# Will this change to a Trainium2 kernel pass its check?

The kernel runs 3 model parts in a row (vith, stable3, phimoe) on the 8 cores of one Trainium2 chip. It is written with Tile and Bass and kept as a source tree under src/, which a build step joins into one file. The check builds it, runs it in the instruction-level simulator with the race detector on, and compares the outputs with a reference. The source before the change passes.

## The change

~~~diff
--- a/src/common/norm.py
+++ b/src/common/norm.py
@@ -1,4 +1,4 @@
-from src.common.types import EPS, OP
+from src.common.types import FN, OP
 def part(k, n, x, rows, width, quarters):
     w = width // 4
     for i in quarters:
@@ -23,4 +23,14 @@
     mv = k.t.mv[rows, n % 3]
     k.dve.wait_ge(k.s.n_rs, n + 1)
     k.dve.tensor_scalar(out, x, mv[:, 0:1], mv[:, 2:3], OP.subtract, OP.mult).then_inc(k.s.n_xn, 1)
+def shift(k, n):
+    s, mv = k.s, k.t.mv[:, n % 3]
+    k.pool.tensor_scalar(mv[:, 5:6], mv[:, 0:1], -1.0, None, OP.mult).then_inc(s.n_sh, 1)
+    k.pool.wait_ge(s.n_rs, n + 1)
+    k.pool.wait_ge(s.n_sh, 1)
+    k.pool.tensor_tensor(mv[:, 4:5], mv[:, 5:6], mv[:, 2:3], OP.mult).then_inc(s.n_sh, 1)
+def center_act(k, n, x, rows, out):
+    mv = k.t.mv[rows, n % 3]
+    k.act.wait_ge(k.s.n_sh, 2)
+    k.act.activation(out, x, FN.Identity, scale=mv[:, 2:3], bias=mv[:, 4:5]).then_inc(k.s.n_xn, 1)
 
--- a/src/common/sems.py
+++ b/src/common/sems.py
@@ -4,7 +4,7 @@
     "mark_v", "mark_f", "mark_s",
     "cst", "cst_d",
     "colf", "wsc", "wsv", "wup",
-    "n_st", "n_ag", "n_sd", "n_rs", "n_xn",
+    "n_st", "n_ag", "n_sd", "n_rs", "n_sh", "n_xn",
     "rv",
     "cb_a", "cb_d",
     "rp",
--- a/src/phimoe/finish.py
+++ b/src/phimoe/finish.py
@@ -1,8 +1,7 @@
 from src.common.exchange import GAIN, push, to_first
 from src.common.types import OP
 from src.phimoe.config import ROWS
-def send_input(k, after_a):
-    k.pool.wait_ge(k.s.a_free, after_a)
+def send_input(k):
     for h in range(2):
         dst, src = k.t.res[:, :, h * 128 : h * 128 + 128], k.t.y1[ROWS, h * 1024 : h * 1024 + 1024]
         push(k, dst, src, k.s.r_res, k.s.t_y, rearrange="R (i p) (S n) -> S (R p) i n", sizes={"i": 2, "S": 8})
--- a/src/phimoe/load.py
+++ b/src/phimoe/load.py
@@ -1,6 +1,6 @@
 import concourse.bass as bass
 from src.common.exchange import GAIN, PAIR_GAIN, SENT
-from src.common.stream import load
+from src.common.stream import N, load
 from src.phimoe import experts
 from src.phimoe.config import PIECES
 from src.phimoe.plan import FIRST, MIDDLE, MIDDLE_B
@@ -47,6 +47,8 @@
     for i, arrived in enumerate((k.s.r_h, k.s.r_h1)):
         k.sp.wait_ge(arrived, PAIR_GAIN)
         load(k, f"hall{i}", t.hall[:, i], k.hall[:, i, :], window=8)
+    for n in (N["hall0"], N["hall1"]):
+        k.sp.wait_ge(k.s.ld[n % 16], 16 * (n // 16 + 1))
     for h in range(2):
         cols = slice(h * 1024, h * 1024 + 1024)
         load(k, f"dn02{h}", t.w_dn_a1[:, 0, cols], w[0, 256:384, cols], window=8)
--- a/src/phimoe/norm.py
+++ b/src/phimoe/norm.py
@@ -1,15 +1,16 @@
 from src.common import norm
 from src.common.exchange import SENT, push
 from src.phimoe.config import ROWS
-def part(k, n, after_a, quarters):
-    k.dve.wait_ge(k.s.a_free, after_a)
+def part(k, n, quarters):
     return norm.part(k, n, k.t.y1[ROWS, :2048], ROWS, 2048, quarters)
 def root(k, n, after_a):
-    norm.root(k, n, ROWS, part(k, n, after_a, range(2, 4)))
+    k.dve.wait_ge(k.s.a_free, after_a)
+    norm.root(k, n, ROWS, part(k, n, range(2, 4)))
+    norm.shift(k, n)
 def send(k, n):
     for sem in (k.s.t_p1, k.s.t_p2):
-        k.dve.wait_ge(sem, 2 * SENT)
-    norm.center(k, n, k.t.y1[ROWS, :2048], ROWS, k.t.h[ROWS, :])
+        k.act.wait_ge(sem, 2 * SENT)
+    norm.center_act(k, n, k.t.y1[ROWS, :2048], ROWS, k.t.h[ROWS, :])
     k.pool.wait_ge(k.s.n_xn, n + 1)
     for i, recv in enumerate((k.s.r_h, k.s.r_h1)):
         push(k, k.hall[:, i, :], k.t.h[32 + 16 * i : 48 + 16 * i, :], recv, k.s.t_h, repeat="R p n -> S (R p) n")
--- a/src/stable3/finish.py
+++ b/src/stable3/finish.py
@@ -1,21 +1,23 @@
 from src.common.exchange import GAIN, credit, to_first
 from src.common.fold import chunk, sums
 from src.stable3.out_proj import arrived
-def fold_rows(k, h, a):
-    s, T, pe, act, rows, slot = k.s, k.t, k.pe, k.act, slice(32, 64), k.pa[a % 2]
+def fold_rows(k, h, n):
+    s, T, pe, rows = k.s, k.t, k.pe, slice(32, 64)
+    eng, copy, free, full, ring = ((k.dve, k.dve.tensor_copy, s.d_free, s.d_full, k.pd), (k.act, k.act.copy, s.a_free, s.a_full, k.pa))[h]
+    slot = ring[n % 2]
     for i in range(2):
         pe.wait_ge(arrived(k, i)[h], GAIN)
-    pe.wait_ge(s.a_free, max(a - 1, 0))
+    pe.wait_ge(free, max(n - 1, 0))
     sums(k, slot, T.inbox3, 1280 * h, 320, last=False)
     for c in range(4):
         op = pe.matmul(slot[chunk(c), 0, :320], T.eye[:96, rows], T.y0[:, 320 * c : 320 * c + 320], start=False, stop=True)
-    op.then_inc(s.a_full, 1)
-    act.wait_ge(s.a_full, a + 1)
+    op.then_inc(full, 1)
+    eng.wait_ge(full, n + 1)
     for c in range(4):
         lo = 1280 * h + 320 * c
-        op = act.copy(T.y1[rows, lo : lo + 320], slot[chunk(c), 0, :320])
-    op.then_inc(s.a_free, 1)
-    return a + 1
+        op = copy(T.y1[rows, lo : lo + 320], slot[chunk(c), 0, :320])
+    op.then_inc(free, 1)
+    return n + 1
 def fold_tile(k, i, a):
     s, T, pe, act, slot = k.s, k.t, k.pe, k.act, k.pa[a % 2]
     pe.wait_ge(s.a_free, max(a - 1, 0))
@@ -29,11 +31,11 @@
     act.wait_ge(s.a_full, a + 1)
     act.copy(T.y1b[:, i], slot[:, :, :320]).then_inc(s.a_free, 1)
     return a + 1
-def give_credit(k, after_a):
+def give_credit(k, after_a, after_d):
     k.pool.wait_ge(k.s.a_free, after_a)
+    k.pool.wait_ge(k.s.d_free, after_d)
     credit(k, k.s.cr2)
-def send_rows(k, y1, after_a):
-    k.pool.wait_ge(k.s.a_free, after_a)
+def send_rows(k, y1):
     dst = y1[:, :].rearrange("(i r p) n -> r i p n", i=2, r=8)
     for rank, send in to_first(k):
         send(dst[rank], k.t.y1[32:64, :], k.s.r_y10, k.s.t_y)
--- a/src/stable3/order.py
+++ b/src/stable3/order.py
@@ -63,8 +63,8 @@
     a, d = also("last", a, d)
     for c in range(4):
         a, d = chunk(k, u, c, a, d, flipped, c % 2)
-    if t == 0:
-        qkv.order_tokens(k, 1)
+        if t == 0 and c == 1:
+            qkv.order_tokens(k, 1)
     return a, d
 def first(k, a, d, y0):
     def second_rows(a, d):
@@ -76,30 +76,31 @@
     def third_rows(a, d):
         return a, vith_order.fold(k, 2, d)
     phimoe_load.middle_b(k)
-    a, d = pair(k, 0, a, d, v=second_rows, scores=second_columns, last=third_rows)
+    a, d = pair(k, 0, a, d, v=second_rows, weights=second_columns, last=third_rows)
     phimoe_load.late_b(k, d)
     phimoe_load.late_a0(k)
     vith_finish.send_rows(k, y0, (2, 0), d)
     return a, d
 def second(k, a, d, y1):
     rows = []
-    def fold(a, d):
-        a = finish.fold_rows(k, len(rows), a)
+    def fold_low(a, d):
+        d = finish.fold_rows(k, 0, d)
+        phimoe_norm.part(k, 9, range(2))
+        return a, d
+    def fold_high(a, d):
+        a = finish.fold_rows(k, 1, a)
         rows.append(a)
-        if len(rows) == 1:
-            phimoe_norm.part(k, 9, a, range(2))
-        else:
-            finish.give_credit(k, a)
-            phimoe_finish.send_input(k, a)
-            finish.send_rows(k, y1, a)
+        finish.give_credit(k, a, d)
+        phimoe_finish.send_input(k)
+        finish.send_rows(k, y1)
         return a, d
     def norm(a, d):
-        phimoe_norm.root(k, 9, rows[1])
+        phimoe_norm.root(k, 9, rows[0])
         return a, d
     def send(a, d):
         phimoe_norm.send(k, 9)
         return a, d
     def backs(a, d):
         return a, route.backs(k, d)
-    return pair(k, 2, a, d, v=fold, qk=fold, weights=norm, maxima=send, last=backs)
+    return pair(k, 2, a, d, v=fold_low, qk=fold_high, weights=norm, maxima=send, last=backs)
 
~~~

## Review

The diff adds shift and center_act in src/common/norm.py, which write columns 4 and 5 of the mv tile from the pool engine and read column 4 on the activation engine. Which columns of mv and which semaphores do the neighbouring functions part and root already write, and which engine writes the mean in column 0?

~~~text
$ cat -n src/common/norm.py | sed -n '1,40p'
1	from src.common.types import EPS, OP
2	def part(k, n, x, rows, width, quarters):
3	    w = width // 4
4	    for i in quarters:
5	        op = k.dve.bn_stats(k.t.st[rows, n % 3, i, :], x[:, i * w : (i + 1) * w])
6	    return op
7	def whole(k, n, x, rows):
8	    for i, cols in enumerate((slice(0, 512), slice(512, 1024), slice(1024, 1280))):
9	        op = k.dve.bn_stats(k.t.st[rows, n % 3, i, :], x[:, cols])
10	    return op
11	def root(k, n, rows, last, pieces=4):
12	    s, dve = k.s, k.dve
13	    st, mv = k.t.st[rows, n % 3, :pieces], k.t.mv[rows, n % 3]
14	    last.then_inc(s.n_st, 1)
15	    dve.wait_ge(s.n_st, n + 1)
16	    dve.bn_aggr(mv[:, 0:2], st[:]).then_inc(s.n_ag, 1)
17	    k.pool.wait_ge(s.n_ag, n + 1)
18	    mv = k.t.mv[:, n % 3]
19	    k.pool.tensor_tensor(mv[:, 3:4], mv[:, 1:2], k.t.eps[:, 0:1], OP.add).then_inc(s.n_sd, 1)
20	    k.pool.wait_ge(s.n_sd, n + 1)
21	    k.pool.tensor_tensor(mv[:, 2:3], mv[:, 3:4], k.t.eps[:, 1:2], OP.pow).then_inc(s.n_rs, 1)
22	def center(k, n, x, rows, out):
23	    mv = k.t.mv[rows, n % 3]
24	    k.dve.wait_ge(k.s.n_rs, n + 1)
25	    k.dve.tensor_scalar(out, x, mv[:, 0:1], mv[:, 2:3], OP.subtract, OP.mult).then_inc(k.s.n_xn, 1)
~~~

Root writes columns 0 to 1 on dve for its rows, and pool writes columns 3 and 2 over all rows; no line there goes beyond column 3. Shift in the diff uses columns 4 and 5 and the new semaphore n_sh. Where is mv allocated, how wide is it, who initialises it, and what other lines name mv, FN.Identity or the n_xn semaphore?

~~~text
$ grep -rnE '\bmv\b|FN\b|n_xn|n_rs|\bst\b|a_free, max|eps\b' src
src/stable3/order.py:3:from src.common.types import FN
src/stable3/order.py:36:        warm.table(k, FN.Exp)
src/stable3/finish.py:8:    pe.wait_ge(s.a_free, max(a - 1, 0))
src/stable3/finish.py:21:    pe.wait_ge(s.a_free, max(a - 1, 0))
src/stable3/weights.py:3:from src.common.types import FN, OP
src/stable3/weights.py:14:    act.activation(tmp, T.raw3[:, :, 0, j, :], FN.Copy, scale=col(k, "g_s", j)).then_inc(s.cb_a, 1)
src/stable3/weights.py:27:    pe.wait_ge(s.a_free, max(a - 1, 0))
src/stable3/out_proj.py:8:    pe.wait_ge(s.a_free, max(a - 1, 0))
src/stable3/qkv.py:70:    k.pe.wait_ge(s.a_free, max(a - 1, 0))
src/common/norm.py:5:        op = k.dve.bn_stats(k.t.st[rows, n % 3, i, :], x[:, i * w : (i + 1) * w])
src/common/norm.py:9:        op = k.dve.bn_stats(k.t.st[rows, n % 3, i, :], x[:, cols])
src/common/norm.py:13:    st, mv = k.t.st[rows, n % 3, :pieces], k.t.mv[rows, n % 3]
src/common/norm.py:16:    dve.bn_aggr(mv[:, 0:2], st[:]).then_inc(s.n_ag, 1)
src/common/norm.py:18:    mv = k.t.mv[:, n % 3]
src/common/norm.py:19:    k.pool.tensor_tensor(mv[:, 3:4], mv[:, 1:2], k.t.eps[:, 0:1], OP.add).then_inc(s.n_sd, 1)
src/common/norm.py:21:    k.pool.tensor_tensor(mv[:, 2:3], mv[:, 3:4], k.t.eps[:, 1:2], OP.pow).then_inc(s.n_rs, 1)
src/common/norm.py:23:    mv = k.t.mv[rows, n % 3]
src/common/norm.py:24:    k.dve.wait_ge(k.s.n_rs, n + 1)
src/common/norm.py:25:    k.dve.tensor_scalar(out, x, mv[:, 0:1], mv[:, 2:3], OP.subtract, OP.mult).then_inc(k.s.n_xn, 1)
src/common/warm.py:12:    k.act.activation(k.t.mv[:, 0, 7:8], k.t.eps[:, 0:1], fn)
src/common/sections.py:3:        "eye low lowT one_row sel sel2 cols colf eps st mv rcp upper one_all zero b_qkv row_qkv bcol_a hT xn w_raw w_qkv xs qk v "
src/common/sections.py:9:        "eye low lowT sel eps st mv rcp x1 inbox y0 n1 nT row3 rows4 w3 alln hn w_o3 w_upm cs sn P3a0 P3a1 P3b0 P3b1 part3 "
src/common/sections.py:13:        "eye low lowT sel eps st mv rcp y0 row3 rows4 w3 hn w_o3 cs sn P3a0 P3a1 P3b0 P3b1 part3 y1 qkT3 qk3 v3 mix3 inbox3 "
src/common/consts.py:13:    "eps": (1888, (128, 2), F32, 0, 8),
src/common/consts.py:14:    "st": (1920, (128, 3, 4, 6), F32, 0, 8),
src/common/consts.py:15:    "mv": (2208, (128, 3, 8), F32, 0, 8),
src/common/consts.py:33:    dve.memset(t.eps[:, 0:1], EPS)
src/common/consts.py:34:    dve.memset(t.eps[:, 1:2], -0.5)
src/common/sems.py:7:    "n_st", "n_ag", "n_sd", "n_rs", "n_xn",
src/common/types.py:3:FN, OP, AX = mybir.ActivationFunctionType, mybir.AluOpType, mybir.AxisListType
src/common/softmax.py:1:from src.common.types import FN, OP, SCALE
src/common/softmax.py:24:    k.pe.wait_ge(s.a_free, max(a - 1, 0))
src/common/softmax.py:28:        op = k.act.activation(out, scores, FN.Exp, scale=SCALE)
src/vith/norm2.py:18:    pool.wait_ge(s.n_xn, n + 1)
src/vith/norm2.py:22:    pe.wait_ge(s.n_xn, n + 1)
src/vith/norm2.py:24:    pe.wait_ge(s.a_free, max(a - 1, 0))
src/vith/norm2.py:36:    k.pool.wait_ge(s.n_xn, n + 1)
src/vith/mlp.py:4:from src.common.types import FN
src/vith/mlp.py:19:    pe.wait_ge(s.a_free, max(a - 1, 0))
src/vith/mlp.py:27:    k.act.activation(hidden(k, g)[:, f, cols], ps, FN.Gelu_apprx_tanh, bias=col(k, "b_up", f)).then_inc(s.a_free, 1)
(58 lines in all)
~~~

The mv tile is (128, 3, 8) at offset 2208 in src/common/consts.py line 15, so columns 4 and 5 lie inside it, and src/common/warm.py line 12 uses column 7. The result is cut at 40 lines, so it may not show every user of n_xn, and the lines shown hold no initialiser of mv. The order hunk gives hook v to fold_low; what order do pair's hooks and the a and d counts take?

~~~text
$ cat -n src/stable3/order.py | sed -n '1,80p'
1	from src.common import warm
2	from src.common.exchange import SENT
3	from src.common.types import FN
4	from src.phimoe import finish as phimoe_finish
5	from src.phimoe import load as phimoe_load
6	from src.phimoe import norm as phimoe_norm
7	from src.phimoe import route
8	from src.stable3 import attend, finish, out_proj, qkv
9	from src.vith import finish as vith_finish
10	from src.vith import order as vith_order
11	def chunk(k, i, c, a, d, held, ring):
12	    n = out_proj.project(k, i, c, (a, d)[ring], held, ring)
13	    a, d = (a, n) if ring else (n, d)
14	    if c % 2:
15	        out_proj.send(k, i, c // 2, a, d)
16	    return a, d
17	def scores(k, i, a, d, cols):
18	    for b in range(2):
19	        d = attend.row_max(k, i, b, d, cols)
20	    return d
21	def weights(k, i, a, lifted):
22	    for b in range(2):
23	        a = attend.weights(k, i, b, a, lifted)
24	    return a
25	def pair(k, t, a, d, **extra):
26	    u = t + 1
27	    def also(place, a, d):
28	        return extra[place](a, d) if place in extra else (a, d)
29	    a = rows = qkv.project(k, "qk", t, a)
30	    qkv.rotate(k, t, rows)
31	    d = qkv.project(k, "v", t, d, by=k.dve)
32	    a, d = also("v", a, d)
33	    qkv.project(k, "qk", u, a + 1, range(5))
34	    cols = qkv.columns(k, t, a)
35	    if t == 0:
36	        warm.table(k, FN.Exp)
37	    a = rows = qkv.project(k, "qk", u, a + 1, range(5, 10))
38	    a, d = also("qk", a, d)
39	    qkv.rotate(k, u, rows)
40	    d = scored = scores(k, t, a, d, cols)
41	    a, d = also("scores", a, d)
42	    a = qkv.project(k, "v", u, a)
43	    if t == 2:
44	        phimoe_load.late(k, a)
45	    a = cols = qkv.columns(k, u, a)
46	    d = lifted = attend.lift_tile(k, t, d, scored)
47	    a = weighed = weights(k, t, a, lifted)
48	    a, d = also("weights", a, d)
49	    d = attend.row_max(k, u, 0, d, cols)
50	    a, d = also("maxima", a, d)
51	    d = scored = attend.row_max(k, u, 1, d, cols)
52	    d = mixed = attend.values(k, t, d, weighed)
53	    d = lifted = attend.lift_tile(k, u, d, scored)
54	    a = flipped = out_proj.flip_mix(k, t, a, mixed)
55	    if t == 0:
56	        k.act.wait_ge(k.s.t_p0, 2 * SENT)
57	    a = weighed = weights(k, u, a, lifted)
58	    for c, ring in enumerate((1, 0, 1)):
59	        a, d = chunk(k, t, c, a, d, flipped, ring)
60	    d = mixed = attend.values(k, u, d, weighed)
61	    a, d = chunk(k, t, 3, a, d, flipped, 0)
62	    a = flipped = out_proj.flip_mix(k, u, a, mixed)
63	    a, d = also("last", a, d)
64	    for c in range(4):
65	        a, d = chunk(k, u, c, a, d, flipped, c % 2)
66	    if t == 0:
67	        qkv.order_tokens(k, 1)
68	    return a, d
69	def first(k, a, d, y0):
70	    def second_rows(a, d):
71	        d = vith_order.fold(k, 1, d)
72	        vith_finish.norm_group(k, 8, 1, d)
73	        return a, d
74	    def second_columns(a, d):
75	        return a, vith_finish.flip_group(k, 8, 1, d)
76	    def third_rows(a, d):
77	        return a, vith_order.fold(k, 2, d)
78	    phimoe_load.middle_b(k)
79	    a, d = pair(k, 0, a, d, v=second_rows, scores=second_columns, last=third_rows)
80	    phimoe_load.late_b(k, d)
~~~

Lines 29 to 33 show hook v runs after the v projection on ring d; the second function lies past line 80. In the new order fold_low copies into y1 on dve and part reads y1 by bn_stats on dve with its a_free wait removed, so nothing in the diff waits between them. Does the documentation require a semaphore between dependent instructions of one engine?

~~~text
$ grep -rnE 'same.engine|own (write|result|output)|pipelin|program order|in.order|race detector|back.to.back' docs
(library or docs, not printed)
~~~

Yes in part: docs/trainium-docs/engines/02-vector-engine.md lines 313 to 354 say the drain that follows a Vector instruction is no guarantee for a dependent read on the same engine, and that some instructions are held until the earlier ones finish. Open hazard one is y1, copied by fold_low then read by bn_stats. Under what rule is a second Vector instruction held?

~~~text
$ cat -n docs/trainium-docs/engines/02-vector-engine.md | sed -n '311,366p'
(library or docs, not printed)
~~~

For two measured pairs of consecutive dependent DVE instructions with no semaphore between them, that page reports stale reads by the second, under the default relaxed ordering mode on trn2. A semaphore, which raw code has to write itself, one DVE instruction in between or forced strict ordering removed them. The lines read do not show how the race detector judges the pair. Which library files implement that detector, and how do they order two instructions of one engine?

~~~text
$ grep -rnE '[Rr]ace.?[Dd]etect|same.engine|detect_race' lib/concourse
(library or docs, not printed)
~~~

The result points to lib/concourse/race_detector.pyi, class RaceDetector at line 112; the listed lines do not show the rule for one engine. The y1 hazard turns on that rule. What do the stub's class and method texts say about the ordering of an engine's own instructions, such as per-engine clocks or in-order completion?

~~~text
$ cat -n lib/concourse/race_detector.pyi | sed -n '108,187p'
(library or docs, not printed)
~~~

Lines 108 to 187 of the stub did not show the rule for one engine. The pair still to decide is the dve copy of y1 and the bn_stats read. Do the other places where dve writes through ring d and dve then reads wait on d_free, and is the kernel body inside tile_critical, where Tile adds no waits between the instructions of the body?

~~~text
$ grep -rnE 'dve\.wait_ge\(.*d_free|tile_critical|norm\.(part|whole|root|center)|\bdve *=|by=k\.dve|TileContext' src
src/stable3/order.py:31:    d = qkv.project(k, "v", t, d, by=k.dve)
src/stable3/order.py:90:            phimoe_norm.part(k, 9, a, range(2))
src/stable3/order.py:97:        phimoe_norm.root(k, 9, rows[1])
src/stable3/weights.py:5:    s, T, act, dve = k.s, k.t, k.act, k.dve
src/stable3/qkv.py:55:    s, T, dve = k.s, k.t, k.dve
src/schedule.py:28:    with tc.tile_critical(name="vith", done=done):
src/schedule.py:36:    with tc.tile_critical(name="first", done=done):
src/schedule.py:42:    with tc.tile_critical(name="second", done=done):
src/schedule.py:49:    with tc.tile_critical(name="third", done=done):
src/common/norm.py:12:    s, dve = k.s, k.dve
src/common/consts.py:43:    t, s, dve = k.t, k.s, k.dve
src/common/softmax.py:32:    s, dve = k.s, k.dve
src/vith/norm2.py:10:    k.dve.wait_ge(k.s.d_free, after_d)
src/vith/norm2.py:11:    return norm.part(k, n, k.t.x1[:], ROWS, 1280, range(cols.start // 320, cols.stop // 320))
src/vith/norm2.py:13:    norm.root(k, n, ROWS, last)
src/vith/norm2.py:14:    norm.center(k, n, k.t.x1[:], ROWS, k.t.h2[:])
src/vith/finish.py:28:    k.dve.wait_ge(k.s.d_free, after_d)
src/vith/finish.py:30:    norm.root(k, n, rows, norm.whole(k, n, x, rows), 3)
src/vith/finish.py:31:    norm.center(k, n, x, rows, out)
src/vith/embed.py:11:            last = norm.part(k, t, k.t.xs[:, t], ROWS, 1280, range(2 * n, 2 * n + 2))
src/vith/embed.py:13:            last = norm.whole(k, t, k.t.xs[:, t], ROWS)
src/vith/embed.py:14:    norm.root(k, t, ROWS, last, 3 + (t == 0))
src/vith/embed.py:17:    norm.center(k, t, k.t.xs[:, t], ROWS, k.t.xn[:, t % 2])
src/vith/prep.py:43:    s, T, pe, dve = k.s, k.t, k.pe, k.dve
src/phimoe/experts.py:88:    s, T, pe, dve = k.s, k.t, k.pe, k.dve
src/phimoe/norm.py:6:    return norm.part(k, n, k.t.y1[ROWS, :2048], ROWS, 2048, quarters)
src/phimoe/norm.py:8:    norm.root(k, n, ROWS, part(k, n, after_a, range(2, 4)))
src/phimoe/norm.py:12:    norm.center(k, n, k.t.y1[ROWS, :2048], ROWS, k.t.h[ROWS, :])
src/phimoe/route.py:5:    s, T, dve = k.s, k.t, k.dve
src/phimoe/route.py:8:    dve.wait_ge(s.d_free, after_d)
src/phimoe/route.py:15:    s, T, pe, dve = k.s, k.t, k.pe, k.dve
src/phimoe/route.py:38:    dve.wait_ge(s.d_free, d + 1)
src/phimoe/route.py:42:    T, dve = k.t, k.dve
src/phimoe/route.py:52:    s, T, pe, dve = k.s, k.t, k.pe, k.dve
src/phimoe/route.py:66:    s, T, pe, dve = k.s, k.t, k.pe, k.dve
src/phimoe/finish.py:15:    s, T, pe, dve = k.s, k.t, k.pe, k.dve
~~~

The listing shows dve waits on d_free in src/vith/norm2.py line 10, src/vith/finish.py line 28 and src/phimoe/route.py lines 8 and 38, and tile_critical wraps the sections in src/schedule.py, so the y1 pair counts as unguarded. An earlier hang could still preempt it: what does order_tokens, moved before chunks 2 and 3, wait for, and what is v projection's dve tail?

~~~text
$ cat -n src/stable3/qkv.py | sed -n '1,80p'
1	from src.common.exchange import GAIN
2	from src.common.flip import blocks
3	from src.common.stream import N
4	from src.common.types import I32, ONE, OP
5	from src.stable3.config import HEADS, KT
6	def order_tokens(k, g):
7	    s, T = k.s, k.t
8	    k.pool.wait_ge((s.r_n1, s.r_n2)[g], GAIN)
9	    for t in range(2 * g, 2 * g + 2):
10	        src = T.alln[:, g, :, :, t % 2 * 16 : t % 2 * 16 + 16].rearrange("p r j q -> p j r q")
11	        k.pool.tensor_copy(T.hn[:, :, t * 128 : t * 128 + 128].rearrange("p j (r q) -> p j r q", r=8), src).then_inc(s.hn, 1)
12	def prepare(k, after_a):
13	    T, pool = k.t, k.pool
14	    pool.memset(T.mix3[:, :, 320:], 0.0)
15	    for n in ("cos", "sin"):
16	        pool.wait_ge(k.s.ld[N[n] % 16], 16 * (N[n] // 16 + 1))
17	    for h in range(2):
18	        half = slice(h * 10, h * 10 + 10)
19	        pool.tensor_copy(T.cs[:, :, half], T.angles[:, 0])
20	        pool.tensor_scalar(T.sn[:, :, half], T.angles[:, 1], 2.0 * h - 1.0, None, OP.mult)
21	    pool.wait_ge(k.s.a_full, after_a)
22	    pool.memset(T.v3[:, :, :, 80:81], 1.0)
23	    pool.memset(T.qk3[:, :, :HEADS, 80:82].bitcast(I32), 0)
24	    pool.memset(T.qk3[:, :, HEADS:, 80:82].bitcast(I32), ONE)
25	    pool.memset(T.qk3[:, :, :, 82:].bitcast(I32), 0).then_inc(k.s.cst_d, 1)
26	def project(k, part, t, n, js=range(KT), by=None):
27	    s, T, pe, act = k.s, k.t, k.pe, by or k.act
28	    free, full, ring = (s.d_free, s.d_full, k.pd) if by else (s.a_free, s.a_full, k.pa)
29	    slot, parts = ring[n % 2], {"qk": (0, 1), "v": (2,)}[part]
30	    if js[0] == 0:
31	        pe.wait_ge(s.hn, t + 1)
32	        pe.wait_ge(s.cb_d, 10)
33	        pe.wait_ge(free, max(n - 1, 0))
34	    for j in js:
35	        tokens = T.hn[:, j, t * 128 : t * 128 + 128]
36	        for u, x in enumerate(parts):
37	            pe.matmul(slot[:, u, :320], tokens, T.w3[:, j, x], start=j == 0, stop=False)
38	    if js[-1] < KT - 1:
39	        return n
40	    for u, x in enumerate(parts):
41	        op = pe.matmul(slot[:, u, :320], T.rows4[:], T.row3[:, :, x * 160 : x * 160 + 160], start=False, stop=True)
42	    op.then_inc(full, 1)
43	    act.wait_ge(s.cst_d, 3)
44	    act.wait_ge(full, n + 1)
45	    heads = slot[:, : len(parts), :320].rearrange("p s (h e) -> p s h e", e=80)
46	    if part == "v":
47	        (act.tensor_copy if by else act.copy)(T.v3[:, t, :, :80], heads[:, 0]).then_inc(free, 1)
48	    else:
49	        act.wait_ge(s.rp, 2 * max(t - 1, 0))
50	        rot, rest = (x.rearrange("p (s h) e -> p s h e", s=2) for x in (T.rot[:, t % 2], T.qk3[:, t]))
51	        act.copy(rot, heads[:, :, :, :20])
52	        act.copy(rest[:, :, :, 20:80], heads[:, :, :, 20:]).then_inc(s.a_free, 1)
53	    return n + 1
54	def rotate(k, t, after_a):
55	    s, T, dve = k.s, k.t, k.dve
56	    cs, sn = (x[:, t, :].unsqueeze(1).to_broadcast([128, 8, 20]) for x in (T.cs, T.sn))
57	    rot, turn = T.rot[:, t % 2], T.turn
58	    dve.wait_ge(s.cst_d, 3)
59	    dve.wait_ge(s.a_free, after_a)
60	    dve.wait_ge(s.rp, 2 * t)
61	    dve.tensor_tensor(turn[:, 0], rot, cs, OP.mult)
62	    dve.tensor_tensor(turn[:, 1, :, :10], rot[:, :, 10:], sn[:, :, :10], OP.mult)
63	    dve.tensor_tensor(turn[:, 1, :, 10:], rot[:, :, :10], sn[:, :, 10:], OP.mult).then_inc(s.rp, 1)
64	    dve.wait_ge(s.rp, 2 * t + 1)
65	    dve.tensor_tensor(T.qk3[:, t, :, :20], turn[:, 0], turn[:, 1], OP.add).then_inc(s.rp, 1)
66	def columns(k, t, a):
67	    s, T = k.s, k.t
68	    out = blocks(k.pa[a % 2], 8, 128)
69	    k.pe.wait_ge(s.rp, 2 * t + 2)
70	    k.pe.wait_ge(s.a_free, max(a - 1, 0))
71	    for i in range(8):
72	        op = k.pe.transpose(out[:, i, :], T.qk3[:, t, i, :], T.eye[:])
73	    op.then_inc(s.a_full, 1)
74	    k.act.wait_ge(s.a_full, a + 1)
75	    k.act.copy(T.qkT3[:, :, t * 128 : t * 128 + 128], out).then_inc(s.a_free, 1)
76	    return a + 1
~~~

Order_tokens waits on pool for r_n2 to reach GAIN; the moved call stands in front of the last out_proj.send. The v projection ends in a dve copy to v3, and rotate waits on rp between its own dve steps. Does norm_group or flip_group in src/vith/finish.py send r_n2 before that point, and how does it guard dve reads behind a fold?

~~~text
$ cat -n src/vith/finish.py | sed -n '1,64p'
1	from src.common import norm
2	from src.common.exchange import GAIN, credit, push, to_first
3	from src.common.flip import blocks, flip
4	from src.common.fold import fold
5	from src.vith.config import GROUPS
6	def fold_group(k, g, d):
7	    s, T = k.s, k.t
8	    u = GROUPS[g]
9	    rows = slice(32 * u, 32 * u + 32)
10	    k.pe.wait_ge(s.cst_d, 2)
11	    k.dve.wait_ge(s.xo, 2)
12	    add, out = (lambda c, x=x: x[rows, 320 * c : 320 * c + 320] for x in (T.x1, T.y0))
13	    sel = T.sel if g else T.sel2
14	    return fold(k, d, T.inbox[:, 1 - g % 2], 0, 320, (s.r_in0, s.r_in1)[g % 2], 2 * GAIN * (g // 2 + 1), add, out, sel)
15	def give_credit(k, g, after_d):
16	    k.pool.wait_ge(k.s.d_free, after_d)
17	    if g == 0:
18	        credit(k, k.s.cr0)
19	def send_rows(k, y0, us, after_d):
20	    k.pool.wait_ge(k.s.d_free, after_d)
21	    for rank, send in to_first(k):
22	        for u in us:
23	            dst = y0[u][:, :].rearrange("(i r p) n -> r i p n", r=8, p=16)
24	            send(dst[rank], k.t.y0[32 * u : 32 * u + 32, :], (k.s.r_y00, k.s.r_y01, k.s.r_y02)[u], k.s.t_y)
25	def norm_group(k, n, g, after_d):
26	    u = GROUPS[g]
27	    rows = slice(32 * u, 32 * u + 32)
28	    k.dve.wait_ge(k.s.d_free, after_d)
29	    x, out = k.t.y0[rows, :], k.t.n1[rows, :]
30	    norm.root(k, n, rows, norm.whole(k, n, x, rows), 3)
31	    norm.center(k, n, x, rows, out)
32	def flip_group(k, n, g, d):
33	    s, T, u = k.s, k.t, GROUPS[g]
34	    rows = slice(32 * u, 32 * u + 32)
35	    out = blocks(k.pd[d % 2], 10, 32)
36	    k.pe.wait_ge(s.n_xn, n + 1)
37	    k.pe.wait_ge(s.d_free, max(d - 1, 0))
38	    flip(k, out, T.n1[:], rows, range(10), 10).then_inc(s.d_full, 1)
39	    k.dve.wait_ge(s.d_full, d + 1)
40	    k.dve.tensor_copy(T.nT[:, g], out).then_inc(s.d_free, 1)
41	    k.pool.wait_ge(s.d_free, d + 1)
42	    push(k, T.alln[:, g], T.nT[:, g], (s.r_n1, s.r_n2)[g], s.t_n, repeat="R p j n -> S p R j n")
43	    return d + 1
~~~

Norm_group waits on d_free at line 28 before its dve reads of y0, which fold_low's part lacks, and flip_group pushes r_n2 on pool at line 42, in hook weights ahead of the moved order_tokens, so no self-block shows there. In src/phimoe/load.py, do the added sp waits on hall0 and hall1 stand behind anything that only a later sp load could release?

~~~text
$ cat -n src/phimoe/load.py | sed -n '1,66p'
1	import concourse.bass as bass
2	from src.common.exchange import GAIN, PAIR_GAIN, SENT
3	from src.common.stream import load
4	from src.phimoe import experts
5	from src.phimoe.config import PIECES
6	from src.phimoe.plan import FIRST, MIDDLE, MIDDLE_B
7	from src.vith.load import column
8	def early(k):
9	    column(k, "g_p", k.ins["phimoe_g_m"])
10	    column(k, "b_p", k.ins["phimoe_b_m"])
11	    gates = k.ins["phimoe_gates"].rearrange("(i p) x -> p i x", p=128)
12	    load(k, "gates", k.t.gates[:], gates[:, :, bass.ds(k.pid * 2, 2)])
13	    load(k, "gates_all", k.t.gates_all[:], gates)
14	def piece(k, n, x, i, window):
15	    T, m = k.t, 16 // PIECES
16	    w = k.ins[f"phimoe_w_{n}"][x].rearrange("(p j) n -> p j n", p=128)[:, m * i : m * i + m]
17	    load(k, f"{n}{x}{i}", experts.block(k, n, x, slice(m * i, m * i + m)), w, window=window)
18	def first(k, after_d):
19	    k.sp.wait_ge(k.s.d_full, after_d)
20	    k.sp.wait_ge(k.s.r_h22, GAIN)
21	    for name in FIRST:
22	        piece(k, "gate", int(name[4]), int(name[5]), 4)
23	def middle(k, after_a):
24	    k.sp.wait_ge(k.s.a_free, after_a)
25	    k.sp.wait_ge(k.s.cb_d, 10)
26	    k.sp.wait_ge(k.s.r_in0, 2 * GAIN)
27	    for name in MIDDLE:
28	        piece(k, name[:-2], int(name[-2]), int(name[-1]), 5)
29	def middle_b(k):
30	    k.sp.wait_ge(k.s.r_n1, GAIN)
31	    for name in MIDDLE_B:
32	        piece(k, "up", int(name[2]), int(name[3]), 5)
33	def late_a0(k):
34	    k.sp.wait_ge(k.s.hn, 4)
35	    for j in range(2):
36	        load(k, f"dn0{j}", k.t.w_dn_a0[:, j], k.ins["phimoe_w_down"][0, j * 128 : j * 128 + 128, :], window=4)
37	def late_b(k, after_d):
38	    t, w = k.t, k.ins["phimoe_w_down"]
39	    for sem in (k.s.t_p1, k.s.t_p2, k.s.t_q1):
40	        k.sp.wait_ge(sem, 2 * SENT)
41	    k.sp.wait_ge(k.s.d_full, after_d)
42	    for j in range(3):
43	        load(k, f"dn1{j}", t.w_dn_b[:, j], w[1, j * 128 : j * 128 + 128, :], window=4)
44	def late(k, after_a):
45	    t, w = k.t, k.ins["phimoe_w_down"]
46	    k.sp.wait_ge(k.s.a_full, after_a)
47	    for i, arrived in enumerate((k.s.r_h, k.s.r_h1)):
48	        k.sp.wait_ge(arrived, PAIR_GAIN)
49	        load(k, f"hall{i}", t.hall[:, i], k.hall[:, i, :], window=8)
50	    for h in range(2):
51	        cols = slice(h * 1024, h * 1024 + 1024)
52	        load(k, f"dn02{h}", t.w_dn_a1[:, 0, cols], w[0, 256:384, cols], window=8)
53	    for x in range(2):
54	        load(k, f"dn{x}3", t.w_dn_a1[64 * x : 64 * x + 64, 1], w[x, 384:, :], window=8)
55	    experts.landed(k, k.sp, "dn13")
~~~

The added sp waits name the loads of hall0 and hall1 that line 49 has already issued, and late_b is still called before late_a0 in src/stable3/order.py, so no self-block shows there. Do ROWS of src/phimoe/config.py and the placement of y1 make the bn_stats read overlap the rows 32 to 64 that fold_low copies, and are these two the same memory?

~~~text
$ grep -rnE '^ROWS|"y1"|"h":|"hall"|"mv"|dve\.memset\(t\.mv|N = |"n_st"' src
src/stable3/plan.py:22:    "y1": (178816, (64, 2560), BF, 7, 9),
src/common/stream.py:6:N = {name: n for n, name in enumerate(ORDER)}
src/common/consts.py:15:    "mv": (2208, (128, 3, 8), F32, 0, 8),
src/common/exchange.py:3:GAIN = 16
src/common/exchange.py:4:PAIR_GAIN = 32
src/common/sems.py:7:    "n_st", "n_ag", "n_sd", "n_rs", "n_xn",
src/vith/norm2.py:7:ROWS = slice(0, 96)
src/vith/out_proj.py:5:ROWS = slice(0, 96)
src/vith/embed.py:5:ROWS = slice(0, 128)
src/phimoe/config.py:5:ROWS = slice(32, 64)
src/phimoe/plan.py:25:    "h": (58624, (64, 2048), BF, 7, 7),
src/phimoe/plan.py:26:    "hall": (31744, (128, 2, 2048), BF, 8, 8),
~~~

ROWS is slice(32, 64) and y1 is one tile of (64, 2560) at 178816, so fold_low copies rows 32 to 64 and bn_stats reads the same rows; columns 960 to 1280 of the last copy overlap columns 512 to 1024 of the second read. Between that copy and that read stands the first bn_stats, but no wait. Does the check of the changed kernel report this race?

## Verdict

1. The change moves the low half of fold_rows from act to dve (ring d) and drops the a_free wait from phimoe_norm.part.
2. Before, act copied y1 and dve waited on a_free before bn_stats.
3. Now dve tensor_copy writes y1[32:64] in four pieces of 320 columns, columns 0 to 1280, and bn_stats (common/norm.py line 5, ROWS 32 to 64, width 512) reads columns 0 to 1024 on dve. The last copy, 960 to 1280, meets the second read, 512 to 1024. No wait stands between; d_free is incremented but dve never waits on it there.
4. The Vector engine page reports stale reads for two measured pairs of consecutive dependent DVE instructions without a semaphore (trn2, default relaxed ordering mode) and leaves writing that semaphore to raw code; src/schedule.py uses tile_critical. norm_group (vith/finish.py line 28), norm2.py line 10 and rotate (qkv.py line 64) do wait. This risk weighs most and likely fires.
5. mv columns 4 and 5 fit its 8 columns; shift waits on n_sh and n_rs, and center_act on n_sh 2, after both.
6. order_tokens moves forward, but r_n2 is pushed from flip_group (line 42) in hook weights, ahead of it; no deadlock shows. The sp waits follow the loads they name, and late_b still precedes late_a0.
7. Still open: the detector's treatment of held instructions, the remaining n_xn readers, and placements behind the moved hn copy.

Forecast: data race.

## The check

~~~text
tile_stack_vith_stable3_phimoe.py: 45 modules, 1938 lines
E   concourse.bass_interp.WorkerRaceCondition: Worker process crashed during simulation: 1 (exit code 1), 2 (exit code 1), 4 (exit code 1), 6 (exit code 1), 8 (exit code 1)
E   Worker 1 raised bass_rust.RaceCondition: Single-core race (core 0)
E   READ(timed_kernel/y1_165) without proper synchronization with prior op WRITE(timed_kernel/y1_165) which is DVE instruction #208, but this READ is only synchronized with DVE instructions through #205.
E   Prior Instruction I-7420 : DVE TensorCopy wait:S[d_full]>=56 out=[dt.bfloat16@timed_kernel/y1_165_set+81920:[[2560, 32], [1, 320]]] in=[dt.float32@pd1_set:[[1024, 32], [1, 320]]]  layer=timed_kernel
E   Current Instruction I-7424 : DVE BNStats out=[dt.float32@timed_kernel/st_104_set+2304:[[72, 32], [1, 6]]] in=[dt.bfloat16@timed_kernel/y1_165_set+81920:[[2560, 32], [1, 512]]]  layer=timed_kernel
E   Prior WRITE AP: PhysicalAccessPattern(ap=[[2560, 32], [1, 320]], offset=81920, dtype=dt.bfloat16, dynamic_ap_info=None, memref='timed_kernel/y1_165', memsetref='timed_kernel/y1_165_set', shape_register=None, bass_ap=None)
E   Current READ AP: PhysicalAccessPattern(ap=[[2560, 32], [1, 512]], offset=81920, dtype=dt.bfloat16, dynamic_ap_info=None, memref='timed_kernel/y1_165', memsetref='timed_kernel/y1_165_set', shape_register=None, bass_ap=None)
E   Shadow view of prior WRITE:1662
E   Shadow view of current READ:1672
E   Prior Instruction Traceback:
E     File "test_sim_stack_vith_stable3_phimoe.py", line 1161, in test_tile_stack_vith_stable3_phimoe
E       _rtest()
E     File "test_sim_stack_vith_stable3_phimoe.py", line 867, in test_tile_stack_vith_stable3_phimoe
E       _ret = tile_stack_vith_stable3_phimoe_kernel(tc, ins, outs)
E     File "src/main.py:13, in tile_stack_vith_stable3_phimoe_kernel
E       schedule__run(common_kernel__open_kernel(tc, ins, outs))
E     File "src/schedule.py:43, in schedule__run
E       a, d = stable3_order__second(k, a, d, y1[0])
E     File "src/stable3/order.py:105, in stable3_order__second
E       return stable3_order__pair(k, 2, a, d, v=fold_low, qk=fold_high, weights=norm, maxima=send, last=backs)
E     File "src/stable3/order.py:32, in stable3_order__pair
E       a, d = also("v", a, d)
E     File "src/stable3/order.py:28, in also
E       return extra[place](a, d) if place in extra else (a, d)
E     File "src/stable3/order.py:87, in fold_low
E       d = stable3_finish__fold_rows(k, 0, d)
E     File "src/stable3/finish.py:18, in stable3_finish__fold_rows
E       op = copy(T.y1[rows, lo : lo + 320], slot[common_fold__chunk(c), 0, :320])
E   Current Instruction Traceback:
E     File "test_sim_stack_vith_stable3_phimoe.py", line 1161, in test_tile_stack_vith_stable3_phimoe
E       _rtest()
E     File "test_sim_stack_vith_stable3_phimoe.py", line 867, in test_tile_stack_vith_stable3_phimoe
E       _ret = tile_stack_vith_stable3_phimoe_kernel(tc, ins, outs)
E     File "src/main.py:13, in tile_stack_vith_stable3_phimoe_kernel
E       schedule__run(common_kernel__open_kernel(tc, ins, outs))
E     File "src/schedule.py:43, in schedule__run
E       a, d = stable3_order__second(k, a, d, y1[0])
E     File "src/stable3/order.py:105, in stable3_order__second
E       return stable3_order__pair(k, 2, a, d, v=fold_low, qk=fold_high, weights=norm, maxima=send, last=backs)
E     File "src/stable3/order.py:32, in stable3_order__pair
...
E     File "src/common/norm.py:5, in common_norm__part
E       op = k.dve.bn_stats(k.t.st[rows, n % 3, i, :], x[:, i * w : (i + 1) * w])
E   caused by RuntimeError: in instruction I-7424: OpDebugInfo(OpDebugInfoData { op_name: None, tensorizer_id: None, filename: Some("tile_stack_vith_stable3_phimoe.py"), lineno: Some(944), bass_funcname: Some("common_norm__part"), kernel_name: Some("test_tile_stack_vith_stable3_phimoe:timed_kernel"), 
E   (The other workers' errors are in this exception's `raised`, and on stderr.)
1 failed
~~~

## Finding the cause

The check reports a race on y1: bn_stats at src/common/norm.py line 5 reads y1 written by the dve copy of fold_rows line 18, known only through DVE instruction 205 where 208 is needed. Does fold_low in the changed src/stable3/order.py hold the returned d, so that a wait on d_free for that count can stand directly before part?

~~~text
$ cat -n src/stable3/order.py | sed -n '74,106p'
74	    def second_columns(a, d):
75	        return a, vith_finish.flip_group(k, 8, 1, d)
76	    def third_rows(a, d):
77	        return a, vith_order.fold(k, 2, d)
78	    phimoe_load.middle_b(k)
79	    a, d = pair(k, 0, a, d, v=second_rows, weights=second_columns, last=third_rows)
80	    phimoe_load.late_b(k, d)
81	    phimoe_load.late_a0(k)
82	    vith_finish.send_rows(k, y0, (2, 0), d)
83	    return a, d
84	def second(k, a, d, y1):
85	    rows = []
86	    def fold_low(a, d):
87	        d = finish.fold_rows(k, 0, d)
88	        phimoe_norm.part(k, 9, range(2))
89	        return a, d
90	    def fold_high(a, d):
91	        a = finish.fold_rows(k, 1, a)
92	        rows.append(a)
93	        finish.give_credit(k, a, d)
94	        phimoe_finish.send_input(k)
95	        finish.send_rows(k, y1)
96	        return a, d
97	    def norm(a, d):
98	        phimoe_norm.root(k, 9, rows[0])
99	        return a, d
100	    def send(a, d):
101	        phimoe_norm.send(k, 9)
102	        return a, d
103	    def backs(a, d):
104	        return a, route.backs(k, d)
105	    return pair(k, 2, a, d, v=fold_low, qk=fold_high, weights=norm, maxima=send, last=backs)
~~~

The check named src/stable3/finish.py line 18 as the write of the racing pair. Which instruction of fold_rows increments d_free for the low half, how many times, and what count does the function hand back as d, so that a wait on d_free for that count is met exactly after the fourth copy?

~~~text
$ cat -n src/stable3/finish.py | sed -n '1,44p'
1	from src.common.exchange import GAIN, credit, to_first
2	from src.common.fold import chunk, sums
3	from src.stable3.out_proj import arrived
4	def fold_rows(k, h, n):
5	    s, T, pe, rows = k.s, k.t, k.pe, slice(32, 64)
6	    eng, copy, free, full, ring = ((k.dve, k.dve.tensor_copy, s.d_free, s.d_full, k.pd), (k.act, k.act.copy, s.a_free, s.a_full, k.pa))[h]
7	    slot = ring[n % 2]
8	    for i in range(2):
9	        pe.wait_ge(arrived(k, i)[h], GAIN)
10	    pe.wait_ge(free, max(n - 1, 0))
11	    sums(k, slot, T.inbox3, 1280 * h, 320, last=False)
12	    for c in range(4):
13	        op = pe.matmul(slot[chunk(c), 0, :320], T.eye[:96, rows], T.y0[:, 320 * c : 320 * c + 320], start=False, stop=True)
14	    op.then_inc(full, 1)
15	    eng.wait_ge(full, n + 1)
16	    for c in range(4):
17	        lo = 1280 * h + 320 * c
18	        op = copy(T.y1[rows, lo : lo + 320], slot[chunk(c), 0, :320])
19	    op.then_inc(free, 1)
20	    return n + 1
21	def fold_tile(k, i, a):
22	    s, T, pe, act, slot = k.s, k.t, k.pe, k.act, k.pa[a % 2]
23	    pe.wait_ge(s.a_free, max(a - 1, 0))
24	    for h in range(2):
25	        pe.wait_ge(arrived(k, i)[h], 2 * GAIN)
26	        for c in range(4):
27	            out, lo = slot[chunk(c), h, :320], 320 * c
28	            pe.matmul(out, T.sel[:, i, :], T.inbox3[:, i, 1280 * h + lo : 1280 * h + lo + 320], start=True, stop=False)
29	            op = pe.matmul(out, T.eye[:96, 64:96], T.y0[:, lo : lo + 320], start=False, stop=True)
30	    op.then_inc(s.a_full, 1)
31	    act.wait_ge(s.a_full, a + 1)
32	    act.copy(T.y1b[:, i], slot[:, :, :320]).then_inc(s.a_free, 1)
33	    return a + 1
34	def give_credit(k, after_a, after_d):
35	    k.pool.wait_ge(k.s.a_free, after_a)
36	    k.pool.wait_ge(k.s.d_free, after_d)
37	    credit(k, k.s.cr2)
38	def send_rows(k, y1):
39	    dst = y1[:, :].rearrange("(i r p) n -> r i p n", i=2, r=8)
40	    for rank, send in to_first(k):
41	        send(dst[rank], k.t.y1[32:64, :], k.s.r_y10, k.s.t_y)
42	def send_tile(k, i, y1, after_a):
43	    k.pool.wait_ge(k.s.a_free, after_a)
44	    dst = y1[i][:, :].rearrange("(r p) (h c n) -> r c p h n", r=8, h=2, c=4)
~~~

Yes, fold_low holds the returned d, and fold_rows increments d_free once, at line 19 on the last copy, and returns n + 1; the message's d_full wait of 56 gives n = 55 and d = 56. This patch puts a dve wait on d_free for d before part. Does the changed kernel then pass, or does another hazard of the change show?

The message names bn_stats (src/common/norm.py line 5) reading y1 rows 32 to 64, columns 0 to 512, and the dve copy of fold_rows (src/stable3/finish.py line 18) that wrote columns 0 to 320; the read knows DVE instructions through 205, the write is 208. The copy waits on d_full 56, so n is 55 and d is 56. The fourth copy increments d_free once (line 19), but fold_low (src/stable3/order.py lines 87 and 88) calls part with no dve wait on it. The change moved the copy from act to dve and deleted part's a_free wait without a d_free wait in its place, and in this run program order on dve alone did not count as synchronization for the read.

~~~diff
--- a/src/stable3/order.py
+++ b/src/stable3/order.py
@@ -85,6 +85,7 @@
     rows = []
     def fold_low(a, d):
         d = finish.fold_rows(k, 0, d)
+        k.dve.wait_ge(k.s.d_free, d)
         phimoe_norm.part(k, 9, range(2))
         return a, d
     def fold_high(a, d):
~~~

The dve wait on d_free for d, 56 in this run, follows the last of the four copies and orders all four before both bn_stats reads. The increment comes from an instruction already ahead on dve, so no deadlock arises. The kernel likely passes, though hazards hidden behind this race stay possible.

~~~text
tile_stack_vith_stable3_phimoe.py: 45 modules, 1939 lines
Relative error of output 0 in the simulator: 3.502e-03
Relative error of output 1 in the simulator: 5.018e-03
Relative error of output 2 in the simulator: 6.048e-03
1 passed
~~~

## Why

The change made dve instead of act copy the low half of y1 in fold_rows (src/stable3/finish.py line 18) and removed part's a_free wait. In fold_low (src/stable3/order.py) the bn_stats of src/common/norm.py line 5 then followed those copies on dve with no wait on d_free, which the fourth copy increments. The check raised RaceCondition: the read of y1 was synchronized with DVE instructions only through 205, while the write was 208. The sole edit, a dve wait on d_free for d before part, made the check pass, so the two runs isolate this missing wait.

For the bn_stats of y1 columns 0 to 1024, dve waiting on the counter of whichever engine had copied them held, a_free for act before the change and d_free for dve after the patch, and having neither failed.

Read before the verdict: src/common/norm.py:1-40, src/stable3/order.py:1-80, docs/trainium-docs/engines/02-vector-engine.md:311-366, lib/concourse/race_detector.pyi:108-187, src/stable3/qkv.py:1-80, src/vith/finish.py:1-64, src/phimoe/load.py:1-66.
